# Will this change to a Trainium2 kernel pass its check?

The kernel runs 3 model parts in a row (pythia410, gru, glmedge) on the 8 cores of one Trainium2 chip. It is written with Tile and Bass and kept as a source tree under src/, which a build step joins into one file. The check builds it, runs it in the instruction-level simulator with the race detector on, and compares the outputs with a reference. The source before the change passes.

## The change

~~~diff
--- a/src/common/banks.py
+++ b/src/common/banks.py
@@ -20,11 +20,14 @@
     def __init__(self, banks):
         self.banks, self.k = banks, 0
     def take(self, pe):
-        bank = self.banks[self.k % len(self.banks)]
-        self.k += 1
-        pe.wait(*bank.free)
-        bank.free = ()
-        return bank
+        for _ in self.banks:
+            bank = self.banks[self.k % len(self.banks)]
+            self.k += 1
+            if bank.free is not None:
+                pe.wait(*bank.free)
+                bank.free = None
+                return bank
+        raise RuntimeError("every bank is held")
 def all_banks(nc, stack):
     return [Bank(stack.enter_context(nc.psum_tensor(f"bank{k}", [P, 512], F32))) for k in range(8)]
 
--- /dev/null
+++ b/src/common/fold.py
@@ -0,0 +1,7 @@
+from src.common.names import ALU
+def fold(lane, w, gain, *after):
+    lane.wait(*after)
+    for j in range(w.shape[1]):
+        ins = lane.eng.tensor_scalar(w[:, j, :], w[:, j, :], gain[:, j:j + 1], None, op0=ALU.mult)
+    return lane.mark(ins)
+
--- a/src/common/lanes.py
+++ b/src/common/lanes.py
@@ -1,7 +1,11 @@
 class Lane:
     def __init__(self, tc, eng, name):
-        self.eng, self.sem, self.n, self.seen = eng, tc.alloc_semaphore(f"lane_{name}"), 0, {}
+        self.eng, self.sem, self.n, self.seen, self.last = eng, tc.alloc_semaphore(f"lane_{name}"), 0, {}, -1
     def mark(self, ins):
+        at = int(ins.ins.name.split("-")[1])
+        if at <= self.last:
+            raise ValueError(f"{ins.ins.name} is marked behind I-{self.last}")
+        self.last = at
         ins.then_inc(self.sem, 1)
         self.n += 1
         return self.sem, self.n
--- a/src/common/weave.py
+++ b/src/common/weave.py
@@ -2,12 +2,10 @@
     for s in stages:
         for _ in s:
             pass
-def weave(main, side, each=1):
-    for i, _ in enumerate(main):
-        if i % each == each - 1:
-            next(side, None)
-    run(side)
-def chained(*stages):
-    for s in stages:
-        yield from s
+def phase(*rows):
+    order = []
+    for n, (chain, count, start, stop) in enumerate(rows):
+        order += [(start + (stop - start) * (i + 0.5) / count, n, chain) for i in range(count)]
+    for _, _, chain in sorted(order, key=lambda x: x[:2]):
+        next(chain, None)
 
--- a/src/glmedge/output.py
+++ b/src/glmedge/output.py
@@ -8,9 +8,8 @@
     pe.wait(m.mixg_in, m.wo_in)
     for c in range(2):
         pairs = [(m.wo[:, i, c * P:(c + 1) * P], m.mixg[:, 2 * (i // G):2 * (i // G) + 2, (i % G) * B:(i % G + 1) * B]) for i in range(KT)]
-        ins = chain(pe, out[:, c], pairs)
+        a = pe.mark(chain(pe, out[:, c], pairs))
         yield
-    a = pe.mark(ins)
     dve.wait(a)
     x = m.yg[:, bass.ds((pid & 3) * 2, 2), :]
     y = dve.mark(dve.eng.tensor_tensor(m.y2T[:], bank.f32(2, 48), x, op=ALU.add))
--- a/src/glmedge/project.py
+++ b/src/glmedge/project.py
@@ -26,9 +26,8 @@
     for c in (4, 5, 0, 1, 2, 3):
         w = m.wkv[:, :, (c - 4) * P:(c - 3) * P] if c > 3 else m.wq[:, :, c * P:(c + 1) * P]
         pe.wait(m.h_in, *(m.wkv_in if c > 3 else m.wq_in))
-        ins = chain(pe, out[:, c, :], [(w[:, i, :], m.h[:, i, :]) for i in range(KT)])
+        a = pe.mark(chain(pe, out[:, c, :], [(w[:, i, :], m.h[:, i, :]) for i in range(KT)]))
         yield
-    a = pe.mark(ins)
     dve.wait(a, m.rs_in)
     m.qkv_in = dve.mark(dve.eng.tensor_tensor(m.qkv[:], out, m.rs[:, 2, :].unsqueeze(1).to_broadcast([P, 6, B]), op=ALU.mult))
     bank.free = (m.qkv_in,)
--- a/src/gru/loads.py
+++ b/src/gru/loads.py
@@ -1,5 +1,5 @@
 from src.common.names import P, bass
-def vectors(v, stream, i, pid):
+def vectors(v, stream, i):
     for name in ("g_m", "b_m", "b_mup", "b_o", "b_mdown"):
         v.load(stream, "g_" + name, i[name][:])
 def recurrent(m, stream, i, pid):
--- a/src/gru/prepare.py
+++ b/src/gru/prepare.py
@@ -1,5 +1,6 @@
 from src.common.names import ALU, BF16, P
 from src.common.pe import chain, turn
+from src.common.fold import fold
 from src.gru.config import B, KT
 def state(L, m, k, ring):
     pe, dve = L.pe, L.dve
@@ -23,10 +24,7 @@
         ins = chain(pe, out[:, u:u + 1], [(m.wup[:, i, u * P:(u + 1) * P], v.bf16("g_b_m", i)) for i in range(KT)])
     a = pe.mark(ins)
     dve.wait(a)
-    dve.mark(dve.eng.tensor_tensor(m.bup[:], out, v.f32("g_b_mup", 0, 2), op=ALU.add))
-    for i in range(KT):
-        ins = dve.eng.tensor_scalar(m.wup[:, i, :], m.wup[:, i, :], v.f32("g_g_m", i), None, op0=ALU.mult)
-    m.wup_ready = dve.mark(ins)
-    bank.free = (m.wup_ready,)
+    bank.free = (dve.mark(dve.eng.tensor_tensor(m.bup[:], out, v.f32("g_b_mup", 0, 2), op=ALU.add)),)
+    m.wup_ready = fold(L.pool, m.wup, v.f32("g_g_m", 0, KT), a, v.ready)
     yield
 
--- a/src/main.py
+++ b/src/main.py
@@ -37,7 +37,7 @@
         w.ring, w.g.banks = Ring(banks[0:6]), banks[6:8]
         with tc.tile_critical(name="all"):
             w.L = L = Lanes(tc)
-            w.S, w.Q = Stream(tc, L.sp, "w", 12), Stream(tc, L.act, "v", 8)
+            w.S, w.Q = Stream(tc, L.sp, "w", 16), Stream(tc, L.act, "v", 12)
             w.X = SimpleNamespace(**{n: Channel(tc, L, n, d) for n, d in CHANNELS.items()})
             w.v = Vectors(w.k)
             w.k.ready = consts.make(L, w.k)
--- a/src/pythia410/down.py
+++ b/src/pythia410/down.py
@@ -19,4 +19,5 @@
         yield
     m.mixT_free[r] = m.hid_free[r] = b
     m.recv_in[c], m.part_sent = X.part.swap(m.recv[:], m.part[:], "R p S t -> S p R t", m.part_in[c], m.xg_in.get(c - 1))
+    yield
 
--- a/src/pythia410/loads.py
+++ b/src/pythia410/loads.py
@@ -14,7 +14,8 @@
     m.wqkv_in = [stream.load(m.wqkv[:, :, a * P:(a + 1) * P], i[k].rearrange("(p k) c -> p k c", p=P)) for a, k in enumerate(("w_q", "w_k", "w_v"))]
 def up_weights(m, stream, i):
     m.wup_in = [stream.load(m.wup[:, 4 * a:4 * a + 4, :], i["w_up"].rearrange("(p k) c -> p k c", p=P)[:, 4 * a:4 * a + 4, :]) for a in range(2)]
-def down_weights(m, stream, i, pid):
+def down_weights(m, stream, i):
     m.wdn_in = [stream.load(m.wo[:], i["w_o"][:, :]), stream.load(m.wdn[:], i["w_down"].rearrange("(p k) c -> p k c", p=P))]
+def columns(m, stream, i, pid):
     m.xc_in = stream.load(m.xc[:], i["x"].rearrange("(t p) c -> p t c", p=P)[:, :, bass.ds(pid * P, P)])
 
--- a/src/pythia410/prepare.py
+++ b/src/pythia410/prepare.py
@@ -1,3 +1,4 @@
+from src.common.fold import fold
 from src.common.names import ALU, BF16, P
 from src.common.pe import chain, turn
 from src.pythia410.config import KT, NT, T
@@ -30,11 +31,11 @@
     out = bank.f32(384)
     chain(pe, out, [(m.vecb[:, 8 + j:9 + j].to_broadcast([P, P]), m.wqkv[:, j, :]) for j in range(KT)], last=False)
     a = pe.mark(chain(pe, out, [(k.ones[0:1, :], m.brow[:].rearrange("o a p -> o (a p)"))], first=False))
-    dve.wait(a, m.vec_ready)
-    for j in range(KT):
-        dve.eng.tensor_scalar(m.wqkv[:, j, :], m.wqkv[:, j, :], m.vec[:, j:j + 1], None, op0=ALU.mult)
-    m.wqkv_ready = dve.mark(dve.eng.tensor_copy(m.bqkv[:].rearrange("p a e -> p (a e)"), out))
-    bank.free = (m.wqkv_ready,)
+    fold(L.pool, m.wqkv, m.vec[:, 0:KT], a, m.vec_ready)
+    dve.wait(a)
+    m.bqkv_in = dve.mark(dve.eng.tensor_copy(m.bqkv[:].rearrange("p a e -> p (a e)"), out))
+    bank.free = (m.bqkv_in,)
+    m.wqkv_ready = (L.pool.sem, L.pool.n)
 def up(L, m, ring):
     pe, dve = L.pe, L.dve
     bank = ring.take(pe)
@@ -43,13 +44,11 @@
     for h in range(4):
         ins = chain(pe, out[:, h:h + 1], [(m.wup[:, j, h:512:4], m.vecb[:, 24 + j:25 + j]) for j in range(KT)])
     a = pe.mark(ins)
-    dve.wait(a)
+    dve.wait(a, m.vec_ready)
     b = dve.mark(dve.eng.tensor_tensor(m.bup[:], out, m.vec[:, 32:36], op=ALU.add))
     dve.eng.tensor_tensor(m.bout[:], m.vec[:, 36:37], m.vec[:, 37:38], op=ALU.add)
     bank.free = (b,)
     dve.wait(b)
     dve.eng.tensor_scalar(m.bup[:], m.bup[:], 0.5, None, op0=ALU.mult)
-    for j in range(KT):
-        ins = dve.eng.tensor_scalar(m.wup[:, j, :], m.wup[:, j, :], m.vec[:, 16 + j:17 + j], None, op0=ALU.mult)
-    m.wup_ready = dve.mark(ins)
+    m.wup_ready = fold(L.pool, m.wup, m.vec[:, 16:16 + KT], a, m.vec_ready)
 
--- a/src/pythia410/qkv.py
+++ b/src/pythia410/qkv.py
@@ -12,7 +12,7 @@
         a = pe.mark(chain(pe, bank.f32(384), [(m.xT[:, c % 2, i, j * P:(j + 1) * P], m.wqkv[:, i, :]) for i in range(KT)]))
         m.wqkv_done = a
         s = bank.f32(6, 64)
-        dve.wait(a, m.qb_free[j])
+        dve.wait(a, m.qb_free[j], m.bqkv_in)
         r = dve.mark(add(m.fr[:, j], s[:, 0:4, 0:16], m.bqkv[:, 0:4, 0:16], op=ALU.add))
         q = dve.mark(add(m.qb[:, j, :, 16:64], s[:, 0:4, 16:64], m.bqkv[:, 0:4, 16:64], op=ALU.add))
         m.v_in[t] = dve.mark(add(m.va[:, t, :, 0:64], s[:, 4:6, :], m.bqkv[:, 4:6, :], op=ALU.add))
--- a/src/pythia410/total.py
+++ b/src/pythia410/total.py
@@ -36,4 +36,5 @@
     yield
     dst = y0d[2 * c * P:(2 * c + 2) * P, :].rearrange("(j p) (r c) -> p j r c", p=P, c=P)
     m.rows_in[c], m.rows_sent = X.rows.gather(dst, m.rowsT[:], "R p j c -> S p j R c", r)
+    yield
 
--- a/src/schedule.py
+++ b/src/schedule.py
@@ -1,5 +1,4 @@
-from src.common.names import BF16, F32, P
-from src.common.weave import run
+from src.common.weave import phase, run
 from src.glmedge import attend as e_attend
 from src.glmedge import loads as e_loads
 from src.glmedge import prepare as e_prepare
@@ -17,32 +16,37 @@
 from src.pythia410.total import total
 from src.pythia410.up import up
 def begin(w):
-    L, S, Q, k, v, p, g, e = w.L, w.S, w.Q, w.k, w.v, w.p, w.g, w.e
+    L, S, Q, k, p, ring = w.L, w.S, w.Q, w.k, w.p, w.ring
+    loads.x_tile(p, S, w.pi, 0)
+    loads.x_tile(p, S, w.pi, 1)
+    loads.qkv_weights(p, S, w.pi)
+    loads.x_tile(p, S, w.pi, 2)
+    loads.vectors(p, Q, w.pi)
+    loads.small(p, Q, w.pi)
+    loads.up_weights(p, S, w.pi)
+    loads.down_weights(p, S, w.pi)
+    run(ln(L, p, k, ring, 0))
+    prepare.qkv(L, p, k, ring)
+    prepare.angles(L, p, k, ring)
+    prepare.up(L, p, ring)
+    prepare.constants(L, p, k)
+    run(qkv(L, p, k, ring, 0), up(L, p, ring, 0))
+def others(w):
+    L, k, v, g, e = w.L, w.k, w.v, w.g, w.e
     e_prepare.tables(L, e)
-    prepare.constants(L, p, k)
-    loads.vectors(p, Q, w.pi)
-    g_loads.vectors(v, Q, w.gi, w.pid)
-    e_loads.vectors(v, Q, w.ei)
-    loads.small(p, Q, w.pi)
-    e_loads.angles(e, Q, w.ei)
-    for t in range(3):
-        loads.x_tile(p, S, w.pi, t)
-    loads.qkv_weights(p, S, w.pi)
-    loads.up_weights(p, S, w.pi)
-    loads.down_weights(p, S, w.pi, w.pid)
-    g_loads.recurrent(g, S, w.gi, w.pid)
-    g_loads.mlp(g, S, w.gi)
-    e_loads.values(e, S, w.ei)
-    prepare.qkv(L, p, k, w.ring)
-    prepare.angles(L, p, k, w.ring)
+    g_loads.vectors(v, w.S, w.gi)
+    e_loads.vectors(v, w.S, w.ei)
+    e_loads.angles(e, w.S, w.ei)
+    yield
     v.turn(L, w.ring.take(L.pe), k.ident, k.ready)
-    prepare.up(L, p, w.ring)
-    run(g_prepare.state(L, g, k, w.ring), g_prepare.mlp(L, g, v, w.ring), e_prepare.rotation(L, e, k))
+    yield from g_prepare.state(L, g, k, w.ring)
+    yield from e_prepare.rotation(L, e, k)
 def front(w, c):
     L, p, ring = w.L, w.p, w.ring
-    for t in range(2 * c, min(2 * c + 2, 10)):
+    for t in (2 * c, 2 * c + 1):
         if t not in p.x_in:
             loads.x_tile(p, w.S, w.pi, t)
+    w.more[c]()
     yield from ln(L, p, w.k, ring, c)
     yield from qkv(L, p, w.k, ring, c)
     yield from up(L, p, ring, c)
@@ -53,17 +57,23 @@
             yield from f(L, p, w.k, ring, t)
     yield from attend.turn_mix(L, p, w.k, ring, c)
     yield from down(L, p, ring, w.X, c)
-def close(w, c):
-    yield from total(w.L, w.p, w.k, w.ring, w.X, c, w.y0d)
-def gru_step(w, s):
-    yield from steps.drive(w.L, w.g, w.k, w.p.xg, w.p.xg_in, s)
-    yield from steps.step(w.L, w.g, w.X, s)
-def gru_rows(w, n):
-    L, g, ring, (s0, s1) = w.L, w.g, w.ring, GROUPS[n]
-    yield from g_mlp.project(L, g, w.v, ring, w.X, w.p.odd, s0, s1)
-    yield from g_mlp.norm(L, g, w.k, ring, s0, s1)
-    yield from g_mlp.widen(L, g, ring, w.X, s0, s1)
-    yield from g_mlp.narrow(L, g, w.v, w.k, ring, w.X, w.y1d, w.e.yg[:], s0, s1)
+def back_pieces(c):
+    groups = sum(-(-(t + 1) // 4) for t in (2 * c, 2 * c + 1))
+    return 4 * groups + 2 + 4 + 1 + 8 + 1
+def close(w):
+    for c in range(5):
+        yield from total(w.L, w.p, w.k, w.ring, w.X, c, w.y0d)
+def gru_steps(w):
+    for s in range(8):
+        yield from steps.drive(w.L, w.g, w.k, w.p.xg, w.p.xg_in, s)
+        yield from steps.step(w.L, w.g, w.X, s)
+def gru_rows(w):
+    L, g, ring = w.L, w.g, w.ring
+    for s0, s1 in GROUPS:
+        yield from g_mlp.project(L, g, w.v, ring, w.X, w.p.odd, s0, s1)
+        yield from g_mlp.norm(L, g, w.k, ring, s0, s1)
+        yield from g_mlp.widen(L, g, ring, w.X, s0, s1)
+        yield from g_mlp.narrow(L, g, w.v, w.k, ring, w.X, w.y1d, w.e.yg[:], s0, s1)
 def glm_keys(w):
     for q in range(6):
         e_loads.keys(w.e, w.S, w.ei, q)
@@ -78,17 +88,20 @@
     yield from e_attend.mix(L, e, ring, w.X)
     yield from output(L, e, k, ring, w.X, w.pid, w.y2d)
 def everything(w):
+    S, p = w.S, w.p
+    w.more = {1: lambda: (g_loads.recurrent(w.g, S, w.gi, w.pid), loads.columns(p, S, w.pi, w.pid)),
+              2: lambda: g_loads.mlp(w.g, S, w.gi),
+              3: lambda: (e_loads.values(w.e, S, w.ei), e_loads.kv_weights(w.e, S, w.ei)), 4: lambda: None}
     begin(w)
-    for c in range(5):
-        run(front(w, c), back(w, c), close(w, c))
-    run(glm_keys(w))
-    p = w.p
-    e_loads.kv_weights(w.e, w.S, w.ei)
-    e_loads.q_weights(w.e, w.S, w.ei, p.wqkv_done, *p.xh_free)
-    e_loads.out_weights(w.e, w.S, w.ei, p.xT_free[0])
-    for s in range(8):
-        run(gru_step(w, s))
-    for n in range(5):
-        run(gru_rows(w, n))
-    run(glm(w))
+    C, G, R, K, E = close(w), gru_steps(w), gru_rows(w), glm_keys(w), glm(w)
+    phase((back(w, 0), back_pieces(0), 0, 1), (front(w, 1), 13, 0, 0.9), (others(w), 4, 0.3, 0.9))
+    phase((back(w, 1), back_pieces(1), 0, 1), (front(w, 2), 13, 0, 0.9), (C, 3, 0.15, 0.25), (G, 5, 0.5, 0.8),
+          (g_prepare.mlp(w.L, w.g, w.v, w.ring), 2, 0.8, 1))
+    phase((back(w, 2), back_pieces(2), 0, 1), (front(w, 3), 13, 0, 0.9), (G, 5, 0, 0.2), (C, 3, 0.2, 0.3), (R, 7, 0.2, 0.9), (G, 5, 0.5, 0.8), (K, 2, 0.5, 1))
+    phase((back(w, 3), back_pieces(3), 0, 1), (front(w, 4), 13, 0, 0.7), (G, 5, 0, 0.2), (C, 3, 0.2, 0.3), (R, 7, 0.2, 0.9), (G, 5, 0.5, 0.8), (K, 4, 0, 1))
+    e_loads.q_weights(w.e, S, w.ei, p.wqkv_done, *p.xh_free)
+    e_loads.out_weights(w.e, S, w.ei, p.xT_free[0])
+    phase((back(w, 4), back_pieces(4), 0, 1), (G, 5, 0, 0.2), (C, 3, 0.2, 0.3), (R, 7, 0.2, 0.9), (G, 5, 0.45, 0.7), (G, 5, 0.8, 0.95), (E, 12, 0.3, 1))
+    phase((C, 3, 0, 0.2), (R, 7, 0.1, 0.5), (E, 10, 0, 1), (R, 7, 0.5, 1))
+    run(C, G, K, R, E)
 
~~~

## Review

The change reorders the whole schedule, moves weight folds to the pool lane, adds a hold rule for banks and deepens two streams. Open hazards: generator counts in phase leaving tails unrun, marks out of order, cyclic waits. How does Lane mark, wait and remember what it has seen?

~~~text
$ cat -n src/common/lanes.py | sed -n '1,17p'
1	class Lane:
2	    def __init__(self, tc, eng, name):
3	        self.eng, self.sem, self.n, self.seen = eng, tc.alloc_semaphore(f"lane_{name}"), 0, {}
4	    def mark(self, ins):
5	        ins.then_inc(self.sem, 1)
6	        self.n += 1
7	        return self.sem, self.n
8	    def wait(self, *marks):
9	        for sem, n in filter(None, marks):
10	            if self.seen.get(sem.num, 0) < n:
11	                self.eng.wait_ge(sem, n)
12	                self.seen[sem.num] = n
13	class Lanes:
14	    def __init__(self, tc, name=""):
15	        nc = tc.nc
16	        for k, eng in (("pe", nc.tensor), ("act", nc.scalar), ("dve", nc.vector), ("pool", nc.gpsimd), ("sp", nc.sync)):
17	            setattr(self, k, Lane(tc, eng, name + k))
~~~

Lane.mark counts up per engine and the changed mark raises ValueError if an instruction is marked behind a later one; Lane.wait skips waits already seen. What does src/pythia410/ln.py yield and free?

~~~text
$ cat -n src/pythia410/ln.py | sed -n '1,33p'
1	from src.common.names import ALU, BF16, P
2	from src.common.norms import rsqrt
3	from src.common.pe import turn
4	from src.pythia410.config import EPS, KT, XR, D
5	def ln(L, m, k, ring, c):
6	    pe, act, dve = L.pe, L.act, L.dve
7	    e = dve.eng
8	    for j in range(2):
9	        x = m.xin[:, (2 * c + j) % XR, :]
10	        dve.wait(m.x_in[2 * c + j])
11	        e.bn_stats(m.st[:, j, 0, :], x[:, 0:512])
12	        a = dve.mark(e.bn_stats(m.st[:, j, 1, :], x[:, 512:1024]))
13	        dve.wait(a)
14	        a = dve.mark(e.bn_aggr(m.mv[:, j, :], m.st[:, j].rearrange("p a s -> p (a s)")))
15	        yield
16	    dve.wait(a)
17	    _, r = rsqrt(dve, m.rs[:], m.mv[:, :, 1], EPS, [m.sc[:, i, :] for i in range(3)])
18	    yield
19	    for j in range(2):
20	        t = 2 * c + j
21	        dve.wait(r, m.xh_free[j])
22	        a = dve.mark(e.tensor_scalar(m.xh[:, j, :], m.xin[:, t % XR, :], m.mv[:, j, 0:1], m.rs[:, j:j + 1], op0=ALU.subtract, op1=ALU.mult))
23	        m.x_free[t] = a
24	        bank = ring.take(pe)
25	        pe.wait(a, k.ready)
26	        tx = bank.bf16(BF16, KT, P)
27	        for i in range(KT):
28	            ins = turn(pe, tx[:, i, :], m.xh[:, j, i:D:KT], k.ident)
29	        m.xh_free[j] = b = pe.mark(ins)
30	        act.wait(b, m.xT_free[c % 2])
31	        m.xT_in[t] = act.mark(act.eng.copy(m.xT[:, c % 2, :, j * P:(j + 1) * P], tx))
32	        bank.free = (m.xT_in[t],)
33	        yield
~~~

The question for src/pythia410/qkv.py is how many yields one chunk makes, which marks guard qk, va, fr and qb, and where xT and wqkv are waited for.

~~~text
$ cat -n src/pythia410/qkv.py | sed -n '1,31p'
1	from src.common.names import ALU, BF16, P
2	from src.common.pe import chain, turn
3	from src.pythia410.config import KT
4	from src.pythia410.rope import rope
5	def qkv(L, m, k, ring, c):
6	    pe, act, dve = L.pe, L.act, L.dve
7	    add = dve.eng.tensor_tensor
8	    for j in range(2):
9	        t = 2 * c + j
10	        bank = ring.take(pe)
11	        pe.wait(m.xT_in[t], m.wqkv_ready)
12	        a = pe.mark(chain(pe, bank.f32(384), [(m.xT[:, c % 2, i, j * P:(j + 1) * P], m.wqkv[:, i, :]) for i in range(KT)]))
13	        m.wqkv_done = a
14	        s = bank.f32(6, 64)
15	        dve.wait(a, m.qb_free[j])
16	        r = dve.mark(add(m.fr[:, j], s[:, 0:4, 0:16], m.bqkv[:, 0:4, 0:16], op=ALU.add))
17	        q = dve.mark(add(m.qb[:, j, :, 16:64], s[:, 0:4, 16:64], m.bqkv[:, 0:4, 16:64], op=ALU.add))
18	        m.v_in[t] = dve.mark(add(m.va[:, t, :, 0:64], s[:, 4:6, :], m.bqkv[:, 4:6, :], op=ALU.add))
19	        bank.free = (m.v_in[t],)
20	        turned = rope(L.pool, m, t, j, r)
21	        yield
22	        bank = ring.take(pe)
23	        pe.wait(q, turned)
24	        tq = bank.bf16(BF16, 4, P)
25	        for i in range(4):
26	            ins = turn(pe, tq[0:64, i, :], m.qb[:, j, i, :], k.ident)
27	        m.qb_free[j] = b = pe.mark(ins)
28	        act.wait(b)
29	        m.qk_in[t] = act.mark(act.eng.copy(m.qk[0:64, :, t * P:(t + 1) * P], tq[0:64]))
30	        bank.free = (m.qk_in[t],)
31	        yield
~~~

The question for src/pythia410/up.py is how many yields one chunk makes, whether code stands after the last of them, and which marks guard xb, sq, tn, hid and xT.

~~~text
$ cat -n src/pythia410/up.py | sed -n '1,36p'
1	from math import pi, sqrt
2	from src.common.names import ACT, ALU, P
3	from src.common.pe import chain
4	from src.pythia410.config import CH, KT
5	A = sqrt(2 / pi)
6	def up(L, m, ring, c):
7	    pe, act, dve = L.pe, L.act, L.dve
8	    for hh in range(2):
9	        bank = ring.take(pe)
10	        s = bank.f32(2, CH)
11	        pe.wait(m.xT_in[2 * c + 1], m.wup_ready)
12	        for a in range(2):
13	            h = 2 * hh + a
14	            ins = chain(pe, s[:, a, :], [(m.wup[:, i, h:512:4], m.xT[:, c % 2, i, :]) for i in range(KT)])
15	            if a == 0:
16	                yield
17	        done = pe.mark(ins)
18	        if hh == 1:
19	            m.xT_free[c % 2] = done
20	        y, q, t = m.xb[:, hh], m.sq[:, hh], m.tn[:, hh]
21	        act.wait(done, m.xb_free[hh])
22	        for a in range(2):
23	            ins = act.eng.activation(y[:, a, :], s[:, a, :], ACT.Identity, bias=m.bup[:, 2 * hh + a:2 * hh + a + 1], scale=0.5)
24	        e = act.mark(ins)
25	        bank.free = (e,)
26	        dve.wait(e)
27	        x = dve.mark(dve.eng.tensor_tensor(q, y, y, op=ALU.mult))
28	        dve.wait(x)
29	        x = dve.mark(dve.eng.tensor_scalar(q, q, 8 * 0.044715 * A, 2 * A, op0=ALU.mult, op1=ALU.add))
30	        dve.wait(x)
31	        x = dve.mark(dve.eng.tensor_tensor(q, q, y, op=ALU.mult))
32	        act.wait(x)
33	        x = act.mark(act.eng.activation(t, q, ACT.Tanh))
34	        dve.wait(x, m.hid_free[c % 2])
35	        m.xb_free[hh] = m.hid_in[c] = dve.mark(dve.eng.scalar_tensor_tensor(m.hid[:, c % 2, 2 * hh:2 * hh + 2, :], t, 1.0, y, op0=ALU.add, op1=ALU.mult))
36	        yield
~~~

Front makes 5, 4 and 4 yields, thirteen as scheduled, each part ending on a yield. New hazard: wup_ready is now a pool mark, so bup's order to act in up.py lines 21-23 is open. Which marks in src/pythia410/prepare.py cover bup, vec, csr and brow?

~~~text
$ cat -n src/pythia410/prepare.py | sed -n '1,54p'
1	from src.common.names import ALU, BF16, P
2	from src.common.pe import chain, turn
3	from src.pythia410.config import KT, NT, T
4	def constants(L, m, k):
5	    g = L.pool.eng
6	    a = L.pool.mark(g.memset(m.va[:, :, :, 64:65], 1.0))
7	    L.pool.wait(k.ready, a)
8	    L.pool.wait(L.pool.mark(g.memset(m.qk[64:66, 2:4, :], 1.0)))
9	    m.ones_in = L.pool.mark(g.affine_select(m.qk[64:66, 2:4, :], m.qk[64:66, 2:4, :], pattern=[[-1, 2], [0, T]],
10	                                            compare_op=ALU.is_equal, fill=0.0, base=0, channel_multiplier=1))
11	    L.pool.wait(m.ones_in)
12	def angles(L, m, k, ring):
13	    pe, dve = L.pe, L.dve
14	    bank = ring.take(pe)
15	    pe.wait(k.ready, *m.csr_in)
16	    out = bank.bf16(BF16, 16, NT)
17	    for a in range(2):
18	        for n in range(8):
19	            ins = turn(pe, out[:, 8 * a + n, :], m.csr[:, a, n:1024:8], k.ident)
20	    a = pe.mark(ins)
21	    dve.wait(a)
22	    m.cs_in = dve.mark(dve.eng.tensor_copy(m.cs[:].rearrange("p a n t -> p (a n) t"), out))
23	    bank.free = (m.cs_in,)
24	def qkv(L, m, k, ring):
25	    pe, dve = L.pe, L.dve
26	    dve.wait(*m.vec_in)
27	    m.vec_ready = dve.mark(dve.eng.tensor_copy(m.vec[:], m.vecb[:]))
28	    bank = ring.take(pe)
29	    pe.wait(k.ready, *m.vec_in, *m.wqkv_in, *m.brow_ins)
30	    out = bank.f32(384)
31	    chain(pe, out, [(m.vecb[:, 8 + j:9 + j].to_broadcast([P, P]), m.wqkv[:, j, :]) for j in range(KT)], last=False)
32	    a = pe.mark(chain(pe, out, [(k.ones[0:1, :], m.brow[:].rearrange("o a p -> o (a p)"))], first=False))
33	    dve.wait(a, m.vec_ready)
34	    for j in range(KT):
35	        dve.eng.tensor_scalar(m.wqkv[:, j, :], m.wqkv[:, j, :], m.vec[:, j:j + 1], None, op0=ALU.mult)
36	    m.wqkv_ready = dve.mark(dve.eng.tensor_copy(m.bqkv[:].rearrange("p a e -> p (a e)"), out))
37	    bank.free = (m.wqkv_ready,)
38	def up(L, m, ring):
39	    pe, dve = L.pe, L.dve
40	    bank = ring.take(pe)
41	    pe.wait(*m.wup_in)
42	    out = bank.f32(4)
43	    for h in range(4):
44	        ins = chain(pe, out[:, h:h + 1], [(m.wup[:, j, h:512:4], m.vecb[:, 24 + j:25 + j]) for j in range(KT)])
45	    a = pe.mark(ins)
46	    dve.wait(a)
47	    b = dve.mark(dve.eng.tensor_tensor(m.bup[:], out, m.vec[:, 32:36], op=ALU.add))
48	    dve.eng.tensor_tensor(m.bout[:], m.vec[:, 36:37], m.vec[:, 37:38], op=ALU.add)
49	    bank.free = (b,)
50	    dve.wait(b)
51	    dve.eng.tensor_scalar(m.bup[:], m.bup[:], 0.5, None, op0=ALU.mult)
52	    for j in range(KT):
53	        ins = dve.eng.tensor_scalar(m.wup[:, j, :], m.wup[:, j, :], m.vec[:, 16 + j:17 + j], None, op0=ALU.mult)
54	    m.wup_ready = dve.mark(ins)
~~~

In qkv.py PE waits q, a dve mark after bup's scaling, before up.py marks done for act, so bup stays ordered. The question for src/pythia410/total.py is how many yields each chunk makes and which arrivals and sends of the part, odd and rows channels it waits for.

~~~text
$ cat -n src/pythia410/total.py | sed -n '1,38p'
1	from src.common.names import ALU, BF16, P
2	from src.common.pe import turn
3	from src.pythia410.config import CH
4	def total(L, m, k, ring, X, c, y0d):
5	    pe, act, dve = L.pe, L.act, L.dve
6	    add, e = ALU.add, dve.eng
7	    bank = ring.take(pe)
8	    xT = bank.bf16(BF16, CH)
9	    pe.wait(m.xc_in)
10	    for j in range(2):
11	        ins = turn(pe, xT[:, j * P:(j + 1) * P], m.xc[:, 2 * c + j, :], k.ident)
12	    x = pe.mark(ins)
13	    dve.wait(m.recv_in[c])
14	    a = dve.mark(e.tensor_tensor(m.a4[:], m.recv[:, 0:4, :], m.recv[:, 4:8, :], op=add))
15	    dve.wait(a)
16	    a = dve.mark(e.tensor_tensor(m.a2[:], m.a4[:, 0:2, :], m.a4[:, 2:4, :], op=add))
17	    dve.wait(a)
18	    a = dve.mark(e.scalar_tensor_tensor(m.a4[:, 0, :], m.a2[:, 0, :], m.bout[:], m.a2[:, 1, :], op0=add, op1=add))
19	    dve.wait(a, x, m.y_sent)
20	    y = dve.mark(e.tensor_tensor(m.y0T[:], m.a4[:, 0, :], xT, op=add))
21	    bank.free = (y,)
22	    yield
23	    if c < 4:
24	        dve.wait(y)
25	        o = dve.mark(e.tensor_copy(m.odd[:, c, :], m.y0T[:, 1:CH:2]))
26	        m.xg_in[c], m.odd_sent = X.odd.gather(m.xg[:, :, c * P:(c + 1) * P], m.odd[:, c, :], "R p t -> S p R t", o)
27	    bank = ring.take(pe)
28	    pe.wait(y)
29	    out = bank.bf16(BF16, 2, P)
30	    for j in range(2):
31	        ins = turn(pe, out[:, j, :], m.y0T[:, j * P:(j + 1) * P], k.ident)
32	    m.y_sent = b = pe.mark(ins)
33	    act.wait(b, m.rows_sent)
34	    r = act.mark(act.eng.copy(m.rowsT[:], out))
35	    bank.free = (r,)
36	    yield
37	    dst = y0d[2 * c * P:(2 * c + 2) * P, :].rearrange("(j p) (r c) -> p j r c", p=P, c=P)
38	    m.rows_in[c], m.rows_sent = X.rows.gather(dst, m.rowsT[:], "R p j c -> S p j R c", r)
~~~

Total makes three yields after the change. The question for src/gru/mlp.py is how many yields one group makes and which channel sends and tiles it reuses between groups.

~~~text
$ cat -n src/gru/mlp.py | sed -n '1,76p'
1	from src.common.names import ACT, ALU, P
2	from src.common.norms import rsqrt
3	from src.common.pe import chain
4	from src.gru.config import B, EPS, KT
5	def project(L, m, v, ring, X, odd, s0, s1):
6	    pe, dve, n = L.pe, L.dve, (s1 - s0) * B
7	    bank = ring.take(pe)
8	    pe.wait(m.h_in[s1], m.wo_in)
9	    out = bank.f32(s1 - s0, B)
10	    done = pe.mark(chain(pe, out, [(m.wo[:, i, :], m.hT[:, s0 + 1:s1 + 1, i, :]) for i in range(KT)]))
11	    dve.wait(done, v.ready, m.x1b_sent)
12	    x, x1 = odd.rearrange("p c t -> p (c t)")[:, s0 * B:s1 * B], m.x1[:, s0 * B:s1 * B]
13	    a = dve.mark(dve.eng.scalar_tensor_tensor(m.x1b[:, 0:n], bank.f32(n), v.f32("g_b_o"), x, op0=ALU.add, op1=ALU.add))
14	    b = dve.mark(dve.eng.scalar_tensor_tensor(x1, bank.f32(n), v.f32("g_b_o"), x, op0=ALU.add, op1=ALU.add))
15	    bank.free = (b,)
16	    m.xa_in, m.x1b_sent = X.x1.gather(m.xa[:, :, 0:n], m.x1b[:, 0:n], "R p t -> S p R t", a)
17	    yield
18	def norm(L, m, k, ring, s0, s1):
19	    pe, act, dve, n = L.pe, L.act, L.dve, (s1 - s0) * B
20	    bank = ring.take(pe)
21	    pe.wait(m.xa_in, k.ready)
22	    a = pe.mark(chain(pe, bank.f32(n), [(k.avg[:], m.xa[:, i, 0:n]) for i in range(KT)]))
23	    c, sq = m.cc[:, :, 0:n], m.sq[:, :, 0:n]
24	    dve.wait(a)
25	    a = dve.mark(dve.eng.tensor_tensor(c, m.xa[:, :, 0:n], bank.f32(n).unsqueeze(1).to_broadcast([P, KT, n]), op=ALU.subtract))
26	    bank.free = (a,)
27	    yield
28	    act.wait(a)
29	    b = act.mark(act.eng.square(sq, c))
30	    bank = ring.take(pe)
31	    pe.wait(b)
32	    b = pe.mark(chain(pe, bank.f32(n), [(k.avg[:], m.sq[:, i, 0:n]) for i in range(KT)]))
33	    yield
34	    dve.wait(b)
35	    read, r = rsqrt(dve, m.rs[:, 2, 0:n], bank.f32(n), EPS, [m.rs[:, i, 0:n] for i in range(3)])
36	    bank.free = (read,)
37	    dve.wait(r)
38	    m.norm_in = dve.mark(dve.eng.tensor_tensor(sq, c, m.rs[:, 2, 0:n].unsqueeze(1).to_broadcast([P, KT, n]), op=ALU.mult))
39	    yield
40	def widen(L, m, ring, X, s0, s1):
41	    pe, act, n = L.pe, L.act, (s1 - s0) * B
42	    bank = ring.take(pe)
43	    pe.wait(m.norm_in, m.wup_ready)
44	    out = bank.f32(2, n)
45	    for u in range(2):
46	        ins = chain(pe, out[:, u, :], [(m.wup[:, i, u * P:(u + 1) * P], m.sq[:, i, 0:n]) for i in range(KT)])
47	    a = pe.mark(ins)
48	    act.wait(a, m.hid_sent)
49	    for u in range(2):
50	        ins = act.eng.activation(m.hid[:, u, 0:n], out[:, u, :], ACT.Relu, bias=m.bup[:, u:u + 1])
51	    a = act.mark(ins)
52	    bank.free = (a,)
53	    m.hg_in, m.hid_sent = X.hid.gather(m.hg[:, :, :, 0:n], m.hid[:, :, 0:n], "R p u t -> S p R u t", a)
54	    yield
55	def narrow(L, m, v, k, ring, X, y1d, yg, s0, s1):
56	    pe, act, dve, n = L.pe, L.act, L.dve, (s1 - s0) * B
57	    bank = ring.take(pe)
58	    pe.wait(m.hg_in, m.wdn_in)
59	    a = pe.mark(chain(pe, bank.f32(n), [(m.wdn[:, i, :], m.hg[:, i // 2, i % 2, 0:n]) for i in range(2 * KT)]))
60	    dve.wait(a, m.yg_sent, *getattr(m, "y1b_read", ()))
61	    y = dve.mark(dve.eng.scalar_tensor_tensor(m.y1b[:, 0:n], bank.f32(n), v.f32("g_b_mdown"), m.x1[:, s0 * B:s1 * B], op0=ALU.add, op1=ALU.add))
62	    bank.free = (y,)
63	    if s0 == 0:
64	        m.yg_in, m.yg_sent = X.yg.gather(yg, m.y1b[:, 0:48], "R p t -> S p R t", y)
65	    yield
66	    bank = ring.take(pe)
67	    pe.wait(y)
68	    out = bank.t[:, :].bitcast(m.y1b.dtype)[0:n, 0:P]
69	    b = pe.mark(pe.eng.transpose(out, m.y1b[:, 0:n], k.ident[:]))
70	    m.y1b_read = (b,)
71	    act.wait(b, m.rows_sent)
72	    r = act.mark(act.eng.copy(m.rows[0:n, :], out))
73	    bank.free = (r,)
74	    dst = y1d[s0 * B:s1 * B, :].rearrange("p (r c) -> p r c", c=P)
75	    m.rows_in, m.rows_sent = X.rows1.gather(dst, m.rows[0:n, :], "R p c -> S p R c", r)
76	    yield
~~~

A group makes seven yields. Which banks and marks does src/glmedge/attend.py hold across yields, and how many yields does it make?

~~~text
$ cat -n src/glmedge/attend.py | sed -n '1,72p'
1	from src.common.names import ACT, ALU, AX, BF16, P
2	from src.common.pe import turn
3	from src.glmedge.config import B, G, SCALE
4	from src.glmedge.plan import BG
5	def scores(L, m, k, ring):
6	    pe, act, dve = L.pe, L.act, L.dve
7	    dve.wait(m.qT_in, m.kn_in)
8	    pr = dve.mark(dve.eng.tensor_tensor(m.pr[:], m.qT[:], m.kn[:].unsqueeze(2).to_broadcast([P, B, G]), op=ALU.mult))
9	    bank = ring.take(pe)
10	    s = bank.f32(2, BG)
11	    pe.wait(m.qT_in, *m.kT_ins)
12	    for b in range(B):
13	        for j in range(2):
14	            ins = pe.eng.matmul(s[:, j, G * b:G * b + G], m.kT[:, b, j, :], m.qT[:, b, :], start=True, stop=True)
15	        if b == B // 2:
16	            yield
17	    a = pe.mark(ins)
18	    act.wait(a)
19	    a = act.mark(act.eng.copy(m.sT[:], s))
20	    bank.free = (a,)
21	    yield
22	    m.s = bank = ring.take(pe)
23	    s = bank.t[0:BG, 0:257]
24	    pe.wait(a, pr)
25	    for j in range(2):
26	        pe.eng.transpose(s[:, j * P:(j + 1) * P], m.sT[:, j, :], m.ident32[:])
27	    m.s_in = pe.mark(pe.eng.matmul(s[:, 256:257], m.pr[:].rearrange("p b g -> p (b g)"), m.one[:], start=True, stop=True))
28	    yield
29	def soft(L, m, k, ring):
30	    pe, act, dve = L.pe, L.act, L.dve
31	    e, s = dve.eng, m.s.t[0:BG, 0:257]
32	    dve.wait(m.s_in)
33	    a = dve.mark(e.tensor_reduce(m.mx[:, 0:1], s, axis=AX.X, op=ALU.max, negate=True))
34	    dve.wait(a)
35	    a = dve.mark(e.tensor_scalar(m.mx[:, 1:2], m.mx[:, 0:1], SCALE, None, op0=ALU.mult))
36	    act.wait(a)
37	    a = act.mark(act.eng.activation(m.p[:], s, ACT.Exp, bias=m.mx[:, 1:2], scale=SCALE, accum_out=m.den[:, 0:1]))
38	    m.s.free = (a,)
39	    dve.wait(a)
40	    a = dve.mark(e.reciprocal(m.den[:, 1:2], m.den[:, 0:1]))
41	    dve.wait(a)
42	    a = dve.mark(e.tensor_scalar(m.pb[:], m.p[:], m.den[:, 1:2], None, op0=ALU.mult))
43	    dve.wait(a, m.sel_in)
44	    b = dve.mark(e.tensor_tensor(m.pn[:], m.sel[:], m.pb[:, 256:257].to_broadcast([BG, B]), op=ALU.mult))
45	    bank = ring.take(pe)
46	    pe.wait(b)
47	    t = bank.t[:, :].bitcast(BF16)[:, 0:3 * BG].rearrange("p (j x) -> p j x", x=BG)
48	    for j in range(2):
49	        turn(pe, t[:, j, :], m.pb[:, j * P:(j + 1) * P], k.ident)
50	    a = pe.mark(turn(pe, t[0:B, 2, :], m.pn[:], k.ident))
51	    dve.wait(a)
52	    dve.mark(e.tensor_copy(m.pT[:], t[:, 0:2, :]))
53	    m.pT_in = dve.mark(e.tensor_copy(m.pnT[:], t[0:B, 2, :]))
54	    bank.free = (m.pT_in,)
55	    yield
56	def mix(L, m, ring, X):
57	    pe, dve = L.pe, L.dve
58	    bank = ring.take(pe)
59	    o = bank.f32(BG)
60	    pe.wait(m.pT_in, m.vn_in, *m.vc_in)
61	    pe.eng.matmul(o, m.vn[:], m.pnT[:], start=True, stop=False)
62	    for b in range(B):
63	        for j in range(2):
64	            ins = pe.eng.matmul(o[:, G * b:G * b + G], m.vc[:, b, j, :], m.pT[:, j, G * b:G * b + G], start=False, stop=(b == B - 1 and j == 1))
65	        if b == B // 2:
66	            yield
67	    a = pe.mark(ins)
68	    dve.wait(a)
69	    a = dve.mark(dve.eng.tensor_copy(m.mixb[:].rearrange("p g b -> p b g"), bank.f32(B, G)))
70	    bank.free = (a,)
71	    m.mixg_in, m.mixb_sent = X.mix.gather(m.mixg[:], m.mixb[:].rearrange("p g b -> p (g b)"), "R p x -> S p R x", a)
72	    yield
~~~

In src/glmedge/attend.py the marks at lines 17 and 67 belong to matmuls after the yields, and the stages make 3, 1 and 2 yields; scores trusts kT_ins at line 11. How many yields do keys and rotation in src/glmedge/prepare.py make, and when is kT_ins complete?

~~~text
$ cat -n src/glmedge/prepare.py | sed -n '1,40p'
1	from src.common.names import ALU, BF16, P
2	from src.common.pe import turn
3	from src.glmedge.config import B, G
4	def tables(L, m):
5	    g, pool = L.pool.eng, L.pool
6	    a = [pool.mark(g.memset(m.swap[:], 0.0)), pool.mark(g.memset(m.one[:], 1.0)), pool.mark(g.memset(m.csb[:, 0:1], 1.0))]
7	    m.cs_clear = pool.mark(g.memset(m.csb[:, 1:2], 0.0))
8	    pool.wait(*a, m.cs_clear)
9	    g.affine_select(m.swap[:, :, 0], m.swap[:, :, 0], pattern=[[-2, 64]], compare_op=ALU.not_equal, fill=-1.0, base=-1, channel_multiplier=1)
10	    m.swap_in = pool.mark(g.affine_select(m.swap[:, :, 1], m.swap[:, :, 1], pattern=[[-2, 64]], compare_op=ALU.not_equal, fill=1.0, base=0, channel_multiplier=1))
11	    pool.wait(m.swap_in)
12	    pool.wait(pool.mark(g.memset(m.sel[:], 1.0)))
13	    pool.wait(pool.mark(g.affine_select(m.sel[:], m.sel[:], pattern=[[-G, B]], compare_op=ALU.is_ge, fill=0.0, base=0, channel_multiplier=1)))
14	    m.sel_in = pool.mark(g.affine_select(m.sel[:], m.sel[:], pattern=[[G, B]], compare_op=ALU.is_ge, fill=0.0, base=G - 1, channel_multiplier=-1))
15	    pool.wait(m.sel_in)
16	def rotation(L, m, k):
17	    dve = L.dve
18	    e = dve.eng
19	    dve.wait(*m.cs_in, m.swap_in, k.ready)
20	    e.tensor_copy(m.ident32[:], k.ident[:])
21	    a = dve.mark(e.tensor_copy(m.csf[:], m.csb[:]))
22	    dve.wait(a)
23	    a = dve.mark(e.tensor_scalar(m.rt[:], m.swap[:].rearrange("p i r -> p (i r)"), m.csf[:, 1:2], None, op0=ALU.mult))
24	    dve.wait(a)
25	    m.rt_in = dve.mark(e.scalar_tensor_tensor(m.rt[:], k.ident[:], m.csf[:, 0:1], m.rt[:], op0=ALU.mult, op1=ALU.add))
26	    yield
27	def keys(L, m, k, ring, q):
28	    pe, lane = L.pe, L.act if q % 2 else L.dve
29	    bank = ring.take(pe)
30	    pe.wait(m.kc_in[q], k.ready)
31	    out = bank.bf16(BF16, 8, P)
32	    for i in range(8):
33	        ins = turn(pe, out[:, i, :], m.kc[:, q % 2, i // 2, i % 2, :], k.ident)
34	    m.kc_free[q % 2] = a = pe.mark(ins)
35	    lane.wait(a)
36	    dst = m.kT[:, 4 * q:4 * q + 4].rearrange("p b j s -> p (b j) s")
37	    m.kT_in = lane.mark((lane.eng.copy if q % 2 else lane.eng.tensor_copy)(dst, out))
38	    m.kT_ins = getattr(m, "kT_ins", []) + [m.kT_in]
39	    bank.free = (m.kT_in,)
40	    yield
~~~

Keys makes one yield per q, so six are complete before phase 4 starts, and rotation makes one. The counts of E and the mark order in glmedge stay open. How do rms, project and rotate in src/glmedge/project.py hold banks, yield and mark, and which inputs do they await?

~~~text
$ cat -n src/glmedge/project.py | sed -n '1,51p'
1	from src.common.names import ALU, BF16, CORES, P, bass
2	from src.common.norms import rsqrt
3	from src.common.pe import chain
4	from src.glmedge.config import B, EPS, G, KT
5	def rms(L, m, v, k, ring, pid, yg_in):
6	    pe, act, dve = L.pe, L.act, L.dve
7	    act.wait(yg_in)
8	    y = act.mark(act.eng.copy(m.y[:], m.yg[:, :, bass.ds((pid & 1) * B, B)]))
9	    act.wait(y)
10	    a = act.mark(act.eng.square(m.sqy[:], m.y[:]))
11	    dve.wait(y, v.ready)
12	    for i in range(2):
13	        ins = dve.eng.tensor_tensor(m.h[:, 8 * i:8 * i + 8, :], m.y[:], v.f32("e_g_a", 8 * i, 8).unsqueeze(2).to_broadcast([P, 8, B]), op=ALU.mult)
14	    m.h_in = dve.mark(ins)
15	    bank = ring.take(pe)
16	    pe.wait(a)
17	    a = pe.mark(chain(pe, bank.f32(B), [(k.avg[:], m.sqy[:, i, :]) for i in range(CORES)]))
18	    dve.wait(a)
19	    read, m.rs_in = rsqrt(dve, m.rs[:, 2, :], bank.f32(B), EPS, [m.rs[:, i, :] for i in range(3)])
20	    bank.free = (read,)
21	    yield
22	def project(L, m, ring):
23	    pe, dve = L.pe, L.dve
24	    bank = ring.take(pe)
25	    out = bank.f32(6, B)
26	    for c in (4, 5, 0, 1, 2, 3):
27	        w = m.wkv[:, :, (c - 4) * P:(c - 3) * P] if c > 3 else m.wq[:, :, c * P:(c + 1) * P]
28	        pe.wait(m.h_in, *(m.wkv_in if c > 3 else m.wq_in))
29	        ins = chain(pe, out[:, c, :], [(w[:, i, :], m.h[:, i, :]) for i in range(KT)])
30	        yield
31	    a = pe.mark(ins)
32	    dve.wait(a, m.rs_in)
33	    m.qkv_in = dve.mark(dve.eng.tensor_tensor(m.qkv[:], out, m.rs[:, 2, :].unsqueeze(1).to_broadcast([P, 6, B]), op=ALU.mult))
34	    bank.free = (m.qkv_in,)
35	    yield
36	def rotate(L, m, k, ring):
37	    pe, act, dve = L.pe, L.act, L.dve
38	    bank, other = ring.take(pe), ring.take(pe)
39	    pe.wait(m.qkv_in, m.rt_in)
40	    out = bank.f32(5, B)
41	    a = pe.mark(pe.eng.matmul(out, m.rt[:], m.qkv[:, 0:5, :], start=True, stop=True))
42	    vt = other.t[:, :].bitcast(BF16)[0:B, 0:P]
43	    b = pe.mark(pe.eng.transpose(vt, m.qkv[:, 5, :], k.ident[:]))
44	    dve.wait(a)
45	    m.qT_in = dve.mark(dve.eng.tensor_copy(m.qT[:].rearrange("p b g -> p g b"), out[:, 0:G, :]))
46	    m.kn_in = dve.mark(dve.eng.tensor_copy(m.kn[:], out[:, G, :]))
47	    bank.free = (m.kn_in,)
48	    act.wait(b)
49	    m.vn_in = act.mark(act.eng.copy(m.vn[:], vt))
50	    other.free = (m.vn_in,)
51	    yield
~~~

The stages of src/glmedge/project.py make 1, 7 and 1 yields; with scores that is the twelve of E in phase 4, and line 38 takes two banks without a yield between. How does src/pythia410/down.py yield, hold its banks and guard part, recv and mixT?

~~~text
$ cat -n src/pythia410/down.py | sed -n '1,21p'
1	from src.common.names import CORES, P
2	from src.common.pe import chain
3	from src.pythia410.config import CH
4	def down(L, m, ring, X, c):
5	    pe, act, r = L.pe, L.act, c % 2
6	    for dd in range(CORES // 2):
7	        bank = ring.take(pe)
8	        s = bank.f32(2, CH)
9	        pe.wait(m.mixT_in[c], m.hid_in[c], *m.wdn_in)
10	        for a in range(2):
11	            cols = slice((2 * dd + a) * P, (2 * dd + a + 1) * P)
12	            ins = chain(pe, s[:, a, :], [(m.wo[:, cols], m.mixT[:, r, :])] + [(m.wdn[:, i, cols], m.hid[:, r, i, :]) for i in range(4)])
13	            if a == 0:
14	                yield
15	        b = pe.mark(ins)
16	        act.wait(b, m.part_sent)
17	        m.part_in[c] = act.mark(act.eng.copy(m.part[:, 2 * dd:2 * dd + 2, :], s))
18	        bank.free = (m.part_in[c],)
19	        yield
20	    m.mixT_free[r] = m.hid_free[r] = b
21	    m.recv_in[c], m.part_sent = X.part.swap(m.recv[:], m.part[:], "R p S t -> S p R t", m.part_in[c], m.xg_in.get(c - 1))
~~~

In down.py eight yields stand before the swap, so the added one makes nine, matching back_pieces, and line 21 waits on xg_in of the chunk before. How does src/gru/prepare.py yield in state and mlp, and which marks do its writes and the bank carry?

~~~text
$ cat -n src/gru/prepare.py | sed -n '1,31p'
1	from src.common.names import ALU, BF16, P
2	from src.common.pe import chain, turn
3	from src.gru.config import B, KT
4	def state(L, m, k, ring):
5	    pe, dve = L.pe, L.dve
6	    bank = ring.take(pe)
7	    pe.wait(k.ready, *m.h0_in)
8	    out = bank.bf16(BF16, 9, B)
9	    for i in range(9):
10	        ins = turn(pe, out[:, i, :], m.h0[:, i, :], k.ident)
11	    a = pe.mark(ins)
12	    dve.wait(a)
13	    dve.mark(dve.eng.tensor_copy(m.state[:], out[:, 8, :]))
14	    m.h_in[0] = dve.mark(dve.eng.tensor_copy(m.hT[:, 0], out[:, 0:8, :]))
15	    bank.free = (m.h_in[0],)
16	    yield
17	def mlp(L, m, v, ring):
18	    pe, dve = L.pe, L.dve
19	    bank = ring.take(pe)
20	    pe.wait(v.ready, m.wup_in)
21	    out = bank.f32(2)
22	    for u in range(2):
23	        ins = chain(pe, out[:, u:u + 1], [(m.wup[:, i, u * P:(u + 1) * P], v.bf16("g_b_m", i)) for i in range(KT)])
24	    a = pe.mark(ins)
25	    dve.wait(a)
26	    dve.mark(dve.eng.tensor_tensor(m.bup[:], out, v.f32("g_b_mup", 0, 2), op=ALU.add))
27	    for i in range(KT):
28	        ins = dve.eng.tensor_scalar(m.wup[:, i, :], m.wup[:, i, :], v.f32("g_g_m", i), None, op0=ALU.mult)
29	    m.wup_ready = dve.mark(ins)
30	    bank.free = (m.wup_ready,)
31	    yield
~~~

State and mlp make one yield each, so others has three yields under four nexts and mlp one under two. Output's later lines stay open with pool support of tensor_scalar. Does the check on the changed kernel agree that the hazards worked through are closed?

## Verdict

1. The change interleaves the chains with phase, moves the weight folds to the pool and lets take skip held banks.
2. Weighing most: up.py line 23 reads bup on act; wup_ready used to be a dve mark behind bup's scaling and is now a pool mark. In qkv.py line 23 PE waits q, a dve mark issued after that scaling, before up marks done. For the GRU bup, norm_in at mlp.py line 43 does the same. Both closed.
3. bqkv gets bqkv_in; the folds wait on the PE chain and on vec_ready or v.ready.
4. Counts: front makes 5+4+4 yields, thirteen; down and total end on a new yield; keys makes one per q, so kT_ins is full before scores.
5. recv and part keep the xg_in wait at down.py line 21; total of the chunk before is issued earlier in the phase.
6. Marks across yields in project.py and output.py are moved; waits name marks already issued, so no cycle was found.
7. Open: output.py's later lines and pool support of tensor_scalar; likely harmless.

Forecast: passes.

## The check

~~~text
tile_stack_pythia410_gru_glmedge.py: 38 modules, 1179 lines
Relative error of output 0 in the simulator: 3.758e-03
Relative error of output 1 in the simulator: 5.037e-03
Relative error of output 2 in the simulator: 6.010e-03
1 passed
~~~

## What the pass rests on

The check passed with relative errors of 3.758e-03, 5.037e-03 and 6.010e-03, so the verdict held. The fold's move to the pool makes the handover of wqkv a candidate for the deciding wait. Where do wqkv_ready and the pool mark behind it stand over the whole of src/?

~~~text
$ grep -rnE 'wqkv_ready|bqkv_in|fold\(' src
src/gru/prepare.py:28:    m.wup_ready = fold(L.pool, m.wup, v.f32("g_g_m", 0, KT), a, v.ready)
src/common/fold.py:2:def fold(lane, w, gain, *after):
src/pythia410/prepare.py:34:    fold(L.pool, m.wqkv, m.vec[:, 0:KT], a, m.vec_ready)
src/pythia410/prepare.py:36:    m.bqkv_in = dve.mark(dve.eng.tensor_copy(m.bqkv[:].rearrange("p a e -> p (a e)"), out))
src/pythia410/prepare.py:37:    bank.free = (m.bqkv_in,)
src/pythia410/prepare.py:38:    m.wqkv_ready = (L.pool.sem, L.pool.n)
src/pythia410/prepare.py:53:    m.wup_ready = fold(L.pool, m.wup, m.vec[:, 16:16 + KT], a, m.vec_ready)
src/pythia410/qkv.py:11:        pe.wait(m.xT_in[t], m.wqkv_ready)
src/pythia410/qkv.py:15:        dve.wait(a, m.qb_free[j], m.bqkv_in)
~~~

The grep shows wqkv_ready set at line 38 of src/pythia410/prepare.py and waited for at line 11 of src/pythia410/qkv.py, with the pool's count behind it. Does the kernel fail, and by which detector, when line 38 hands on the dve mark of bqkv in place of the pool mark?

Line 38 of src/pythia410/prepare.py gives PE the pool's count, so the first matmuls of qkv on m.wqkv start after fold has scaled it on the pool. Once the folds left dve, the dve mark m.bqkv_in no longer covers those writes. With m.bqkv_in in its place, the wait at line 11 of qkv.py orders PE behind the dve copy of the bias, but not behind fold's scaling on the pool. The first chain of qkv(0) then reads m.wqkv through line 3 of pe.py while line 5 of fold.py rewrites it, and the race detector should name that pair.

~~~diff
--- a/src/pythia410/prepare.py
+++ b/src/pythia410/prepare.py
@@ -35,7 +35,7 @@
     dve.wait(a)
     m.bqkv_in = dve.mark(dve.eng.tensor_copy(m.bqkv[:].rearrange("p a e -> p (a e)"), out))
     bank.free = (m.bqkv_in,)
-    m.wqkv_ready = (L.pool.sem, L.pool.n)
+    m.wqkv_ready = m.bqkv_in
 def up(L, m, ring):
     pe, dve = L.pe, L.dve
     bank = ring.take(pe)
~~~

A data race is likely: the detector should report a RaceCondition on p_wqkv between the pool's tensor_scalar at line 5 of src/common/fold.py and a PE matmul at line 3 of src/common/pe.py, issued from src/pythia410/qkv.py.

~~~text
tile_stack_pythia410_gru_glmedge.py: 38 modules, 1179 lines
E   concourse.bass_interp.WorkerRaceCondition: Worker process crashed during simulation: 1 (exit code 1), 2 (exit code 1), 3 (exit code 1), 4 (exit code 1), 5 (exit code 1), 6 (exit code 1), 7 (exit code 1), 8 (exit code 1)
E   Worker 1 raised bass_rust.RaceCondition: Single-core race (core 0)
E   READ(timed_kernel/p_wqkv_108) without proper synchronization with prior op WRITE(timed_kernel/p_wqkv_108) which is Pool instruction #13, but this READ is only synchronized with Pool instructions through #12.
E   Prior Instruction I-345 :  PL TensorScalarPtr wait:S[lane_dve]>=19 out=[dt.bfloat16@timed_kernel/p_wqkv_108_set:[[3072, 128], [1, 384]]] in=[dt.bfloat16@timed_kernel/p_wqkv_108_set:[[3072, 128], [1, 384]], dt.float32@timed_kernel/p_vec_121_set:[[38, 128], [1, 1]]] op0=AluOpType.mult reverse0=False op1=AluOpType.bypass reverse1=False apply_transpose=False is_tensor_scalar_addr=False is_scalar_tensor_tensor=False is_tensor_tensor_scan=False negate_second_output=False  layer=timed_kernel
E   Current Instruction I-433 :  PE Matmult wait:S[lane_dve]>=20 out=[dt.float32@bank5_set:[[512, 128], [1, 384]]] in=[dt.bfloat16@timed_kernel/p_wqkv_108_set:[[3072, 128], [1, 384]], dt.bfloat16@timed_kernel/p_xT_111_set:[[4096, 128], [1, 128]]] start_tensor_calc=True stop_tensor_calc=False tile_size=(128, 128) tile_position=(0, 0)  layer=timed_kernel
E   Prior WRITE AP: PhysicalAccessPattern(ap=[[3072, 128], [1, 384]], offset=0, dtype=dt.bfloat16, dynamic_ap_info=None, memref='timed_kernel/p_wqkv_108', memsetref='timed_kernel/p_wqkv_108_set', shape_register=None, bass_ap=None)
E   Current READ AP: PhysicalAccessPattern(ap=[[3072, 128], [1, 384]], offset=0, dtype=dt.bfloat16, dynamic_ap_info=None, memref='timed_kernel/p_wqkv_108', memsetref='timed_kernel/p_wqkv_108_set', shape_register=None, bass_ap=None)
E   Shadow view of prior WRITE:89
E   Shadow view of current READ:89
E   Prior Instruction Traceback:
E     File "test_sim_stack_pythia410_gru_glmedge.py", line 1161, in test_tile_stack_pythia410_gru_glmedge
E       _rtest()
E     File "test_sim_stack_pythia410_gru_glmedge.py", line 867, in test_tile_stack_pythia410_gru_glmedge
E       _ret = tile_stack_pythia410_gru_glmedge_kernel(tc, ins, outs)
E     File "src/main.py:44, in tile_stack_pythia410_gru_glmedge_kernel
E       schedule__everything(w)
E     File "src/schedule.py:95, in schedule__everything
E       schedule__begin(w)
E     File "src/schedule.py:29, in schedule__begin
E       pythia410_prepare__qkv(L, p, k, ring)
E     File "src/pythia410/prepare.py:34, in pythia410_prepare__qkv
E       common_fold__fold(L.pool, m.wqkv, m.vec[:, 0:pythia410_config__KT], a, m.vec_ready)
E     File "src/common/fold.py:5, in common_fold__fold
E       ins = lane.eng.tensor_scalar(w[:, j, :], w[:, j, :], gain[:, j:j + 1], None, op0=common_names__ALU.mult)
E   Current Instruction Traceback:
E     File "test_sim_stack_pythia410_gru_glmedge.py", line 1161, in test_tile_stack_pythia410_gru_glmedge
E       _rtest()
E     File "test_sim_stack_pythia410_gru_glmedge.py", line 867, in test_tile_stack_pythia410_gru_glmedge
E       _ret = tile_stack_pythia410_gru_glmedge_kernel(tc, ins, outs)
E     File "src/main.py:44, in tile_stack_pythia410_gru_glmedge_kernel
E       schedule__everything(w)
E     File "src/schedule.py:95, in schedule__everything
E       schedule__begin(w)
E     File "src/schedule.py:33, in schedule__begin
E       common_weave__run(pythia410_qkv__qkv(L, p, k, ring, 0), pythia410_up__up(L, p, ring, 0))
E     File "src/common/weave.py:3, in common_weave__run
E       for _ in s:
E     File "src/pythia410/qkv.py:12, in pythia410_qkv__qkv
E       a = pe.mark(common_pe__chain(pe, bank.f32(384), [(m.xT[:, c % 2, i, j * common_names__P:(j + 1) * common_names__P], m.wqkv[:, i, :]) for i in range(pythia410_config__KT)]))
E     File "src/common/pe.py:3, in common_pe__chain
E       ins = pe.eng.matmul(out, w, x, start=(first and i == 0), stop=(last and i == len(pairs) - 1))
E   caused by RuntimeError: in instruction I-433: OpDebugInfo(OpDebugInfoData { op_name: None, tensorizer_id: None, filename: Some("tile_stack_pythia410_gru_glmedge.py"), lineno: Some(128), bass_funcname: Some("common_pe__chain"), kernel_name: Some("test_tile_stack_pythia410_gru_glmedge:timed_kernel"), 
E   (The other workers' errors are in this exception's `raised`, and on stderr.)
1 failed
~~~

## Why

In the changed kernel, fold scales p_wqkv on the pool, and line 38 of src/pythia410/prepare.py hands PE the pool lane's count as wqkv_ready, which line 11 of src/pythia410/qkv.py waits for before its matmuls. With that count the check passed. With m.bqkv_in, a dve mark, in its place, the matmul waited for lane_dve at 20, and the detector raised RaceCondition on core 0: the write was Pool instruction 13, while the read was synchronized through 12. These runs isolate this wait alone; the bank skipping, the phase counts, the bup ordering and the other folds were not tried separately. For p_wqkv, a mark on the scaling engine, on its last scaling or behind it, held on dve before the change and on the pool after it, while a dve mark failed once the pool scaled.

Read before the verdict: src/common/lanes.py:1-17, src/pythia410/ln.py:1-33, src/pythia410/qkv.py:1-31, src/pythia410/up.py:1-36, src/pythia410/prepare.py:1-54, src/pythia410/total.py:1-38, src/gru/mlp.py:1-76, src/glmedge/attend.py:1-72, src/glmedge/prepare.py:1-40, src/glmedge/project.py:1-51, src/pythia410/down.py:1-21, src/gru/prepare.py:1-31.
